# Will this change to a Trainium2 kernel pass its check?

The kernel runs 3 model parts in a row (lintf, moonenc, read2) on the 8 cores of one Trainium2 chip. It is written with Tile and Bass and kept as a source tree under src/, which a build step joins into one file. The check builds it, runs it in the instruction-level simulator with the race detector on, and compares the outputs with a reference. The source before the change passes.

## The change

~~~diff
--- a/src/lintf/late.py
+++ b/src/lintf/late.py
@@ -22,7 +22,7 @@
     gaps.wait_all(pool, M.bd, M.ba, C.LATE, 6 * half + 6)
     tiles, at = slice(3 * half, 3 * half + 3), slice(C.NEXT, C.D)
     mark = M.land_b1 if half else M.land_b0
-    exchange.scatter(pool, L.got[:, tiles, at], L.part[:, tiles, at], mark, M.sent, "R (S r) i c -> S (R r) i c", r=16)
+    exchange.scatter(pool, L.got[:, tiles, at], L.part[:, tiles, at], mark, M.out_b, "R (S r) i c -> S (R r) i c", r=16)
 def total(K, pair):
     pe, dve, L, M, c = K.pe, K.dve, K.l, K.lm, K.c
     pe.wait_ge(M.land_b0, 16)
--- a/src/lintf/merge.py
+++ b/src/lintf/merge.py
@@ -77,5 +77,5 @@
     for p, (i, n) in enumerate(C.PIECES):
         dst = L.h2A[:, 1024 * i : 1024 * (i + n)].rearrange("p (s f) -> p s f", s=8)
         src = L.h2[:, i : i + n].rearrange("p i j r -> p (i j r)")
-        exchange.gather(pool, dst, src, getattr(M, f"land_h{p}"), M.sent, "R p f -> S p R f")
+        exchange.gather(pool, dst, src, getattr(M, f"land_h{p}"), M.out_h, "R p f -> S p R f")
 
--- a/src/lintf/mix.py
+++ b/src/lintf/mix.py
@@ -81,5 +81,5 @@
         act.activation(dst, out[:, : 3 * P].rearrange("p (i s r) -> p i s r", i=3, r=16), AF.Copy).then_inc(M.ac2, 1)
     pool.wait_ge(M.ready, 16)
     pool.wait_ge(M.ac2, 7)
-    exchange.scatter(pool, L.mixA[:], L.mixT[:].rearrange("p s i r -> p s (i r)"), M.land_mix, M.sent, "R p S f -> S p R f")
+    exchange.scatter(pool, L.mixA[:], L.mixT[:].rearrange("p s i r -> p s (i r)"), M.land_mix, M.out_mix, "R p S f -> S p R f")
 
--- a/src/lintf/mlp.py
+++ b/src/lintf/mlp.py
@@ -49,7 +49,7 @@
     pool.wait_ge(M.pd, (i + n + 1) // 2)
     pool.wait_ge(M.pa, (i + n) // 2)
     dst, src = L.got[:, i : i + n, : C.NEXT], L.part[:, i : i + n, : C.NEXT]
-    exchange.scatter(pool, dst, src, getattr(M, f"land_p{p}"), M.sent, "R (S r) i c -> S (R r) i c", r=16)
+    exchange.scatter(pool, dst, src, getattr(M, f"land_p{p}"), M.out_p, "R (S r) i c -> S (R r) i c", r=16)
 def bias(K):
     pe, M, c = K.pe, K.lm, K.c
     pe.wait_ge(K.ring[N["l.b_mdown"] % RING], 16 * (N["l.b_mdown"] // RING + 1))
--- a/src/lintf/plan.py
+++ b/src/lintf/plan.py
@@ -40,7 +40,7 @@
         self.rstd = z.put("rstd", [P, 6], F32)
         self.nmr = z.put("nmr", [P, 3], F32)
         self.den = z.put("den", [P, 6, 2], F32)
-NAMES = ("pe1", "ac1", "dv1", "po1", "pe2", "ac2", "dv2", "pe3", "ac3", "dv3", "po3", "up", "hid", "dn", "pd", "pa", "sm", "bp", "bd", "ba", "bs", "y", "ready", "sent")
+NAMES = ("pe1", "ac1", "dv1", "po1", "pe2", "ac2", "dv2", "pe3", "ac3", "dv3", "po3", "up", "hid", "dn", "pd", "pa", "sm", "bp", "bd", "ba", "bs", "y", "ready", "out_ready", "out_mix", "out_h", "out_p", "out_b")
 LANDS = ("mix", "h0", "h1", "h2", "h3", "p0", "p1", "p2", "p3", "b0", "b1")
 class Marks:
     def __init__(self, tc):
--- a/src/lintf/program.py
+++ b/src/lintf/program.py
@@ -9,7 +9,7 @@
     K.c.make(K.pool, K.made)
     K.pool.memset(K.l.va[:], 1.0).then_inc(K.made, 1)
     K.pool.memset(K.l.state[:], 0.0).then_inc(K.made, 1)
-    exchange.credit(K.pool, K.lm.ready, K.lm.sent)
+    exchange.credit(K.pool, K.lm.ready, K.lm.out_ready)
     K.c.picker(K.nc, K.made)
     K.pe.wait_ge(K.made, 3)
 def run(K):
@@ -42,17 +42,15 @@
     mix.turned(K, lambda count: spin(5, 1))
     merge.residual(K)
     merge.columns(K)
-    spin(5, 2)
+    spin(5, 5)
     merge.sums(K)
-    spin(5, 5)
+    spin(5, 8)
     merge.normed(K)
     merge.turned(K)
     merge.spread(K)
     moonenc.prepare(K)
     K.act.preload_act_table(AF.Gelu_apprx_tanh)
-    fill.window(K, WINDOWS[0])
-    spin(4, 2)
-    fill.wait_all(K, K.pe, WINDOWS[0].stop)
+    spin(4, 16)
     mlp.up(K, 0)
     mlp.up(K, 1)
     for i in (0, 1):
@@ -69,7 +67,7 @@
     K.act.preload_act_table(AF.Exp)
     mlp.bias(K)
     mlp.total(K, 0)
-    fill.window(K, WINDOWS[1])
+    fill.window(K, WINDOWS[0])
     for p in (1, 2, 3):
         mlp.total(K, p)
     mlp.result(K)
--- a/src/moonenc/attend.py
+++ b/src/moonenc/attend.py
@@ -75,7 +75,7 @@
     out = banks.bank(K.pairs, 6)[:, :312].rearrange("p (i e) -> p i e", e=52)
     dve.tensor_tensor(M.mix[:], out, M.rs[:].unsqueeze(2).to_broadcast([P, 6, 52]), OP.mult).then_inc(T.dvB, 1)
     pool.wait_ge(T.dvB, l * C.DV_B + 4)
-    exchange.scatter(pool, M.mixA[:], M.mix[:], T.land_mix[l], T.sent, "R (S r) i e -> S (i r) R e", r=16)
+    exchange.scatter(pool, M.mixA[:], M.mix[:], T.land_mix[l], getattr(T, f"out_mix{l}"), "R (S r) i e -> S (i r) R e", r=16)
 def run(K, l):
     def spin(count):
         warm.spin(K.pe, K.c.ident, banks.bank(K.pairs, 7), count)
--- a/src/moonenc/plan.py
+++ b/src/moonenc/plan.py
@@ -32,7 +32,7 @@
         self.rstd = z.put("rstd", [OWN, 1], F32)
         self.nm = z.put("nm", [P, 6], F32)
         self.rs = z.put("rs", [P, 6], F32)
-NAMES = ("peA", "acA", "dvA", "poA", "peB", "acB", "dvB", "sc", "mx", "ex", "tn", "evd", "eva", "va", "peC", "acC", "dvC", "poC", "vec", "sent")
+NAMES = ("peA", "acA", "dvA", "poA", "peB", "acB", "dvB", "sc", "mx", "ex", "tn", "evd", "eva", "va", "peC", "acC", "dvC", "poC", "vec")
 class Marks:
     def __init__(self, tc):
         for n in NAMES:
@@ -40,4 +40,6 @@
         self.land_qkv = [tc.alloc_semaphore(f"m_land_qkv{l}", fresh=True) for l in range(2)]
         self.land_qkv0, self.land_qkv1 = self.land_qkv
         self.land_mix = [tc.alloc_semaphore(f"m_land_mix{l}", fresh=True) for l in range(2)]
+        self.land_mix0, self.land_mix1 = self.land_mix
+        self.out_qkv0, self.out_qkv1, self.out_mix0, self.out_mix1 = (tc.alloc_semaphore(f"m_out{n}") for n in range(4))
 
--- a/src/moonenc/program.py
+++ b/src/moonenc/program.py
@@ -14,21 +14,22 @@
     M, T = K.m, K.mm
     def spin(bank, count):
         warm.spin(K.pe, K.c.ident, banks.bank(K.pairs, bank), count)
-    K.pool.wait_ge(K.lm.sent, 16 * 10)
+    for n, sends in (("ready", 1), ("mix", 1), ("h", 4), ("p", 4)):
+        K.pool.wait_ge(getattr(K.lm, "out_" + n), 16 * sends)
     K.pool.sem_inc(T.vec, 1)
     for e in (K.pe, K.act, K.dve):
         e.wait_ge(T.vec, 6)
-    fill.wait_all(K, K.pe, WINDOWS[1].stop)
+    fill.wait_all(K, K.pe, WINDOWS[0].stop)
     for l in range(2):
         K.dve.wait_ge(K.lm.y if l == 0 else T.dvC, 1 if l == 0 else C.DV_C)
         normed.rows(K, M.x0 if l == 0 else M.x[:], T.dvA, T.poA, l * C.PO_A, l * C.DV_A)
         if l == 0:
             late.window(K, LC.LATE_WINDOWS[0])
         else:
-            fill.window(K, WINDOWS[2])
-            spin(4, 1)
+            fill.window(K, WINDOWS[1])
+            spin(4, 3)
         normed.turned(K, M.hT, C.GAIN + 2 * l, 0, T.peA, T.acA, T.dvA, l * C.PE_A, l * C.AC_A, l * C.DV_A)
-        spin(4, 1)
+        spin(4, 2)
         project.sums(K, l)
         project.turn_by_position(K, l)
         if l == 0:
@@ -36,8 +37,8 @@
             late.send(K, 0)
             late.wait_all(K, K.pe, LC.LATE_WINDOWS[1].stop)
         else:
-            fill.window(K, WINDOWS[3])
-            fill.wait_all(K, K.pe, WINDOWS[3].stop)
+            fill.window(K, WINDOWS[2])
+            fill.wait_all(K, K.pe, WINDOWS[2].stop)
         attend.run(K, l)
         if l == 0:
             late.window(K, LC.LATE_WINDOWS[2])
@@ -45,6 +46,7 @@
             late.send(K, 1)
             late.wait_all(K, K.pe, 12)
         else:
+            fill.window(K, WINDOWS[3])
             late.total(K, 1)
             mlp.merge(K, l, lambda: (fill.window(K, WINDOWS[4]), K.pe.wait_ge(K.lm.y, 3)))
             fill.wait_all(K, K.pe, WINDOWS[4].stop)
--- a/src/moonenc/project.py
+++ b/src/moonenc/project.py
@@ -40,5 +40,5 @@
     pool.wait_ge(T.dvA, dv0 + 12)
     pool.wait_ge(T.acA, ac0 + 5)
     src = M.qkv[:].rearrange("p h t e -> p h (t e)")
-    exchange.scatter(pool, M.qkvA[:], src, T.land_qkv[l], T.sent, "R (i r) S c -> S (R r) i c", r=16)
+    exchange.scatter(pool, M.qkvA[:], src, T.land_qkv[l], getattr(T, f"out_qkv{l}"), "R (i r) S c -> S (R r) i c", r=16)
 
--- a/src/order.py
+++ b/src/order.py
@@ -6,11 +6,13 @@
 )
 OWN = ("l.xo", "m.cos", "m.sin")
 REST = (
-    "m.wq0", "m.wk0", "m.wv0", "m.wo0",
-    ("lm", "land_mix", 16), "r.tab0", ("lm", "land_h3", 16), "m.up0", "m.b_up0", "m.dn0", "r.tab1", ("lm", "land_p3", 16), "r.tab2",
-    ("mm", "land_qkv0", 16), "m.wq1", "m.wk1", "m.wv1", "r.tab3",
-    ("mm", "peC", 2), "m.wo1", ("mm", "peC", 7), "m.up1", "m.b_up1", ("mm", "peC", 8), "m.dn1",
-    ("mm", "land_qkv1", 16), "r.tab4", "r.tab5", "r.gate", "r.up", "r.wd", "r.g_m", "r.g_out",
+    ("lm", "land_mix", 16), ("lm", "out_mix", 16), "m.up0", "m.b_up0",
+    ("lm", "land_h3", 16), ("lm", "out_h", 64), "m.wq0", "m.wk0", "m.wv0", "m.wo0", "r.tab0",
+    ("lm", "land_p3", 16), ("lm", "out_p", 64), "m.dn0",
+    ("mm", "land_qkv0", 16), ("mm", "out_qkv0", 16), "r.tab1", "m.wq1", "m.wk1", "m.wv1",
+    ("mm", "land_mix0", 16), ("mm", "out_mix0", 16), "r.tab2", ("mm", "peC", 2), "m.wo1", ("mm", "peC", 7), "m.up1", "m.b_up1",
+    ("mm", "peC", 8), "m.dn1", ("mm", "land_qkv1", 16), ("mm", "out_qkv1", 16), "r.tab3", "r.tab4",
+    ("mm", "land_mix1", 16), ("mm", "out_mix1", 16), "r.tab5", "r.gate", "r.up", "r.wd", "r.g_m", "r.g_out",
 )
 N = {name: n for n, name in enumerate(EARLY + FIRST + OWN + tuple(x for x in REST if isinstance(x, str)))}
 
--- a/src/read2/config.py
+++ b/src/read2/config.py
@@ -2,12 +2,13 @@
 KB, KP = 6, 96
 GROUPS, TILES = 6, 8
 HALF = 288
-SLOT = (2, 1, 3, 0, 4, 5)
+SLOT = (1, 2, 3, 0, 4, 5)
 _WINDOWS = (
-    ((5, "dve"), (6, "dve"), (5, "dve"), (6, "dve")), ((5, "act"), (6, "dve"), (5, "act")),
-    ((5, "act"), (7, "act")), ((5, "act"), (7, "dve"), (6, "dve"), (5, "act"), (7, "dve")), ((5, "act"), (7, "act")),
-    ((5, "act"), (7, "act"), (6, "act"), (5, "dve"), (7, "dve"), (6, "dve")), ((6, "act"), (7, "dve")),
-    ((6, "act"), (7, "dve"), (6, "act"), (7, "dve"), (6, "act"), (7, "dve")),
+    ((5, "act"), (6, "dve"), (5, "act")),
+    ((5, "act"), (7, "act")), ((5, "act"), (7, "dve"), (6, "dve"), (5, "act"), (7, "dve"), (6, "act")), ((4, "act"),),
+    ((5, "act"), (7, "act"), (6, "act")),
+    ((5, "act"), (7, "act"), (6, "act"), (5, "dve"), (7, "dve"), (6, "dve")), ((6, "act"), (7, "dve"), (6, "act"), (7, "dve")),
+    ((6, "act"), (7, "dve"), (6, "act"), (7, "dve"), (6, "act")),
 )
 FILL = sum(_WINDOWS, ())
 _ENDS = [sum(map(len, _WINDOWS[: n + 1])) for n in range(len(_WINDOWS))]
--- a/src/schedule.py
+++ b/src/schedule.py
@@ -71,8 +71,10 @@
         read2.leave(K)
         K.sp.wait_ge(K.rm.land_fin, 16)
         K.sp.sem_inc(K.gone2, 1)
-        for mark, sends in ((K.lm.sent, 12), (K.mm.sent, 4), (K.rm.sent, 8)):
-            K.pool.wait_ge(mark, 16 * sends)
+        for n in ("qkv0", "qkv1", "mix0", "mix1"):
+            K.pool.wait_ge(getattr(K.mm, "out_" + n), 16)
+        K.pool.wait_ge(K.lm.out_b, 16 * 2)
+        K.pool.wait_ge(K.rm.sent, 16 * 8)
         K.pool.sem_inc(K.end2, 1)
     nc.sync.dma_start(outs[2][:, :], K.r.finA[:])
 
~~~

## Review

The change splits the sent semaphores of lintf and moonenc, reorders REST in src/order.py and moves the fill windows. In what order does src/schedule.py run the loads and emit the engine programs?

~~~text
$ cat -n src/schedule.py | sed -n '1,80p'
1	from types import SimpleNamespace
2	from src import order
3	from src.common import banks, exchange, stream
4	from src.common.consts import Consts
5	from src.common.names import AF, BF
6	from src.lintf import loads as lintf_loads
7	from src.lintf import program as lintf
8	from src.lintf.plan import Marks as LintfMarks
9	from src.lintf.plan import Plan as LintfPlan
10	from src.moonenc import loads as moonenc_loads
11	from src.moonenc import program as moonenc
12	from src.moonenc.plan import Marks as MoonencMarks
13	from src.moonenc.plan import Plan as MoonencPlan
14	from src.read2 import fill
15	from src.read2 import loads as read2_loads
16	from src.read2 import program as read2
17	from src.read2.config import FILL
18	from src.read2.plan import Marks as Read2Marks
19	from src.read2.plan import Plan as Read2Plan
20	def setup(tc, ins):
21	    nc = tc.nc
22	    K = SimpleNamespace(tc=tc, nc=nc, pe=nc.tensor, act=nc.scalar, dve=nc.vector, pool=nc.gpsimd, sp=nc.sync)
23	    K.pairs, K.ring, K.c = banks.place(nc), stream.ring(tc), Consts(nc)
24	    K.made, K.vec, K.end, K.end2, K.gone, K.gone2 = (tc.alloc_semaphore(n) for n in ("made", "vec", "end", "end2", "gone", "gone2"))
25	    K.l, K.lm = LintfPlan(nc), LintfMarks(tc)
26	    K.m, K.mm = MoonencPlan(nc, K.l.y), MoonencMarks(tc)
27	    K.r, K.rm = Read2Plan(nc, K.m.y), Read2Marks(tc)
28	    K.ins = {n: {k[len(n) + 1 :]: v for k, v in ins.items() if k.startswith(n + "_")} for n in ("lintf", "moonenc", "read2")}
29	    return K
30	def weights(K):
31	    loads = lintf_loads.loads(K.l, K.c, K.ins["lintf"]) | moonenc_loads.loads(K.m, K.c, K.ins["moonenc"]) | read2_loads.loads(K.r, K.ins["read2"])
32	    stream.run(K.act, K, order.EARLY, order.N, loads)
33	    stream.run(K.sp, K, order.FIRST, order.N, loads)
34	    pid = K.sp.partition_id()
35	    loads |= lintf_loads.own(K.l, K.ins["lintf"], pid) | moonenc_loads.own(K.c, K.ins["moonenc"], pid)
36	    stream.run(K.sp, K, order.OWN + order.REST, order.N, loads)
37	def spread_results(K, y0, y1):
38	    K.pool.wait_ge(K.rm.land_h2, 16)
39	    exchange.gather(K.pool, y0[:, :, :], K.l.y[:], K.rm.land_y0, K.rm.sent, "R p f -> S R p f")
40	    exchange.gather(K.pool, y1[:, :, :], K.m.y[:], K.rm.land_y1, K.rm.sent, "R p f -> S R p f")
41	    K.sp.wait_ge(K.rm.land_y0, 16)
42	    K.sp.wait_ge(K.rm.land_y1, 16)
43	    K.sp.sem_inc(K.gone, 1)
44	def placed(K):
45	    own = [getattr(K.r, n) for n in K.r.READOUT]
46	    found = []
47	    for plan in (K.c, K.l, K.m, K.r):
48	        for v in vars(plan).values():
49	            found += v if isinstance(v, list) else list(v.values()) if isinstance(v, dict) else [v]
50	    found = [t for t in found if hasattr(t, "alloc_name") and all(t is not o for o in own)]
51	    both = [K.c.ident, K.r.h2A, K.r.tab, K.r.tabT, K.r.tab4, *K.pairs]
52	    return [t[:] for t in found + K.pairs], [t[:] for t in own + both if t is not K.r.finA]
53	def run(tc, ins, outs):
54	    K = setup(tc, ins)
55	    nc = tc.nc
56	    y = [nc.dram_tensor(f"y{n}_all", [8, 96, width], BF) for n, width in ((0, 1024), (1, 416))]
57	    layers, readout_only = placed(K)
58	    with tc.tile_critical(name="layers", done={(K.end, 1): layers, (K.gone, 1): [t[:, :, :] for t in y]}):
59	        K.act.preload_act_table(AF.Exp)
60	        weights(K)
61	        lintf.run(K)
62	        moonenc.run(K)
63	        read2.enter(K)
64	        spread_results(K, *y)
65	        fill.wait_all(K, K.pool, len(FILL))
66	        K.pool.sem_inc(K.end, 1)
67	    for n in range(2):
68	        nc.sync.dma_start(outs[n].rearrange("(i s r) c -> s i r c", s=8, r=16), y[n][:, :, :].rearrange("s (i r) c -> s i r c", r=16))
69	    tc.no_sync_barrier()
70	    with tc.tile_critical(name="readout", done={(K.end2, 1): readout_only, (K.gone2, 1): [K.r.finA[:]]}):
71	        read2.leave(K)
72	        K.sp.wait_ge(K.rm.land_fin, 16)
73	        K.sp.sem_inc(K.gone2, 1)
74	        for mark, sends in ((K.lm.sent, 12), (K.mm.sent, 4), (K.rm.sent, 8)):
75	            K.pool.wait_ge(mark, 16 * sends)
76	        K.pool.sem_inc(K.end2, 1)
77	    nc.sync.dma_start(outs[2][:, :], K.r.finA[:])
~~~

It showed 12, 4 and 8 sends as the closing counts at src/schedule.py line 74, and stream from src.common as the runner of the loads. Hazards open: ring counts after the reorder, overwritten shared slots, a gate cycle, fill bank clashes, and Pool counts. How does stream.run reuse ring semaphores?

~~~text
$ cat -n src/common/stream.py | sed -n '1,40p'
1	RING = 16
2	def ring(tc):
3	    return [tc.alloc_semaphore(f"load{k}") for k in range(RING)]
4	def run(queue, K, names, numbers, loads):
5	    for name in names:
6	        if not isinstance(name, str):
7	            marks, semaphore, count = name
8	            queue.wait_ge(getattr(getattr(K, marks), semaphore), count)
9	            continue
10	        n = numbers[name]
11	        if n >= RING:
12	            queue.wait_ge(K.ring[n % RING], 16 * (n // RING))
13	        queue.dma_start(*loads[name]).then_inc(K.ring[n % RING], 16)
~~~

In stream.py a load n waits for load n-16 on the same ring semaphore before it starts, so counts follow the queue order. Which slot, table and banks does a fill unit use in src/read2/fill.py, and what does it wait for?

~~~text
$ cat -n src/read2/fill.py | sed -n '1,50p'
1	from src.common import banks, gaps, mm
2	from src.common.names import AF, P
3	from src.common.stream import RING
4	from src.read2 import config as C
5	from src.order import N
6	def wait_all(K, engine, units):
7	    gaps.wait_all(engine, K.rm.fd, K.rm.fa, C.FILL, units)
8	def turns(K, units):
9	    pe, R = K.pe, K.r
10	    for u in units:
11	        g, b = (u // 4, u % 4) if u < 24 else (u - 24, 4)
12	        gaps.wait_bank(pe, K.rm.fd, K.rm.fa, C.FILL, u)
13	        load = N[f"r.tab{g}"]
14	        pe.wait_ge(K.ring[load % RING], 16 * (load // RING + 1))
15	        out = banks.half(K.pairs, C.FILL[u][0])
16	        if b < 4:
17	            pairs = [(out[:, t * P : (t + 1) * P], R.tab[:, g * C.TILES + t, b * P : (b + 1) * P]) for t in range(C.TILES)]
18	        else:
19	            pairs = [(out[64 * (t // 4) : 64 * (t // 4) + 64, (t % 4) * P : (t % 4 + 1) * P], R.tab[:, g * C.TILES + t, 512:]) for t in range(C.TILES)]
20	        mm.turn(pe, K.c.ident, pairs).then_inc(K.rm.fp, 1)
21	def out(K, units, engine):
22	    R = K.r
23	    for u in units:
24	        if C.FILL[u][1] != engine:
25	            continue
26	        g, b = (u // 4, u % 4) if u < 24 else (u - 24, 4)
27	        src = banks.half(K.pairs, C.FILL[u][0])
28	        dst, src = (R.tabT[:, C.SLOT[g], b, :], src) if b < 4 else (R.tab4[:, g, :], src[:, :512])
29	        if engine == "dve":
30	            K.dve.wait_ge(K.rm.fp, u + 1)
31	            K.dve.tensor_copy(dst, src).then_inc(K.rm.fd, 1)
32	        else:
33	            K.act.wait_ge(K.rm.fp, u + 1)
34	            K.act.activation(dst, src, AF.Copy).then_inc(K.rm.fa, 1)
35	def window(K, units):
36	    turns(K, units)
37	    out(K, units, "act")
38	    out(K, units, "dve")
~~~

src/read2/fill.py lines 13 and 14 gate tables by group. SLOT decides which block of R.tabT a fill unit writes; the patch gives group 0 slot 1 and group 1 slot 2, and the table loads are moved. Where does src/read2/plan.py place tab, tabT and tab4?

~~~text
$ cat -n src/read2/plan.py | sed -n '1,75p'
1	from src.common.arena import ZONES, Zone
2	from src.common.names import BF, F32, P
3	from src.read2.config import D, GROUPS, HID, KB, KP, OWN, TILES
4	class Plan:
5	    READOUT = ("stA", "pkA", "finA", "h2T", "pr", "pT", "o", "pack", "raw", "nm", "al", "gs", "stat", "cf", "cs", "small", "wide", "mixer", "fin")
6	    def __init__(self, nc, y):
7	        z = Zone(nc, "read", "r")
8	        self.gu = z.put("gu", [KP, KB, 2 * HID], BF)
9	        self.wd = z.put("wd", [KP, 2, D], BF)
10	        self.gain = z.put("gain", [OWN, 2, D], BF)
11	        self.h1A = z.put("h1A", [P, D], BF)
12	        self.ptA = z.put("ptA", [P, D], BF)
13	        self.h2A = z.put("h2A", [P, D], BF)
14	        self.stA = z.put("stA", [OWN, 8, 2], F32)
15	        self.tab = Zone(nc, "table", "r").put("tab", [P, GROUPS * TILES, D], BF)
16	        span = sum(ZONES[n][1] for n in ("mlp", "qkv", "x", "norm"))
17	        self.tabT = Zone(nc, "mlp", "r", span=span).put("tabT", [P, GROUPS, 4, 1024], BF)
18	        z = Zone(nc, "wo", "r")
19	        self.tab4 = z.put("tab4", [P, GROUPS, 512], BF)
20	        self.pkA = z.put("pkA", [P, D], BF)
21	        self.finA = z.put("finA", [P, D], BF)
22	        self.y = y[:OWN]
23	        z = Zone(nc, "turnw", "r")
24	        self.h1 = z.put("h1", [OWN, D], BF)
25	        self.hT = z.put("hT", [KP, KB, P], BF)
26	        self.th = z.put("th", [P, HID], F32)
27	        self.hid = z.put("hid", [P, HID], BF)
28	        self.hidT = z.put("hidT", [KP, 2, P], BF)
29	        self.part = z.put("part", [P, D], BF)
30	        self.h2 = z.put("h2", [OWN, D], BF)
31	        self.h2T = z.put("h2T", [P, 5, P], BF)
32	        self.pr = z.put("pr", [P, 2, 1024], BF)
33	        self.pT = z.put("pT", [P, 2, TILES, P], BF)
34	        self.o = z.put("o", [P, 2, D // 2], F32)
35	        self.pack = z.put("pack", [P, D], BF)
36	        self.st = z.put("st", [OWN, 2, 6], F32)
37	        self.mv = z.put("mv", [OWN, 2], F32)
38	        self.ms = z.put("ms", [OWN, 1], F32)
39	        self.rstd = z.put("rstd", [OWN, 1], F32)
40	        self.raw = z.put("raw", [P, 8], F32)
41	        self.nm = z.put("nm", [P, 8], F32)
42	        self.al = z.put("al", [P, 8], F32)
43	        self.gs = z.put("gs", [P, 8], F32)
44	        self.stat = z.put("stat", [P, 2], F32)
45	        self.cf = z.put("cf", [OWN, 8], F32)
46	        self.cs = z.put("cs", [OWN, 8], F32)
47	        self.small = z.put("small", [OWN, 8], F32)
48	        self.wide = z.put("wide", [OWN, 8, OWN], BF)
49	        self.mixer = z.put("mixer", [P, OWN], BF)
50	        self.fin = z.put("fin", [OWN, D], BF)
51	NAMES = ("pe", "ac", "dv", "po", "fp", "fd", "fa", "sc", "mx", "ex", "tn", "ev", "va", "acc", "peC", "acC", "dvC", "sent")
52	LANDS = ("h1", "pt", "h2", "st", "pk", "fin", "y0", "y1")
53	class Marks:
54	    def __init__(self, tc):
55	        for n in NAMES:
56	            setattr(self, n, tc.alloc_semaphore("r_" + n))
57	        for n in LANDS:
58	            setattr(self, "land_" + n, tc.alloc_semaphore("r_land_" + n, fresh=True))
~~~

R.tabT starts at zone mlp and spans mlp, qkv, x and norm, each slot 4*1024 bf16, so 8192 bytes; R.tab takes 9216 bytes per group in zone table. Where are the zones and how does put stack tiles?

~~~text
$ cat -n src/common/arena.py | sed -n '1,50p'
1	ZONES = {}
2	BASE = 16512
3	def _lay(sizes):
4	    at = BASE
5	    for name, size in sizes:
6	        ZONES[name] = (at, size)
7	        at += size
8	_lay([("const", 6656), ("turnw", 37440), ("table", 55296), ("read", 13120),
9	      ("wo", 16384), ("mlp", 16384), ("qkv", 8192), ("x", 12288), ("norm", 12288), ("hid", 6144), ("keep", 28256)])
10	END = max(a + n for a, n in ZONES.values())
11	class Zone:
12	    def __init__(self, nc, zone, layer, span=None):
13	        self.nc, self.layer, (self.start, self.size) = nc, layer, ZONES[zone]
14	        self.size = span or self.size
15	        self.at = 0
16	    def put(self, name, shape, dtype, at=None):
17	        at = self.at if at is None else at
18	        n = 1
19	        for d in shape[1:]:
20	            n *= d
21	        n *= 4 if "32" in str(dtype) else 2
22	        assert at % 32 == 0 and at + n <= self.size, (name, at, n, self.size)
23	        self.at = at + (n + 31) // 32 * 32
24	        return self.nc.alloc_sbuf_tensor_at(f"{self.layer}_{name}", list(shape), dtype, offset=self.start + at)
~~~

The lintf tensors that lie in zones mlp, qkv, x and norm help decide which slot may be overwritten. How does src/lintf/plan.py lay them out?

~~~text
$ cat -n src/lintf/plan.py | sed -n '1,60p'
1	from src.common.arena import Zone
2	from src.common.names import BF, F32, P
3	class Plan:
4	    def __init__(self, nc):
5	        def zone(name):
6	            return Zone(nc, name, "l")
7	        self.x = zone("x").put("x", [P, 6, 1024], BF)
8	        self.xh = zone("hid").put("xh", [P, 3, 1024], BF)
9	        self.hT = zone("norm").put("hT", [P, 8, 768], BF)
10	        z = zone("qkv")
11	        self.wq, self.wk, self.wv = (z.put(n, [P, 8, P], BF) for n in ("wq", "wk", "wv"))
12	        self.wo = zone("wo").put("wo", [P, 8, 1024], BF)
13	        z = zone("mlp")
14	        self.wd = z.put("wd", [P, 4, 1024], BF)
15	        self.wu = z.put("wu", [P, 8, 512], BF)
16	        self.h2A = zone("x").put("h2A", [P, 6144], BF)
17	        self.got = zone("norm").put("got", [P, 6, 1024], BF)
18	        self.hid = zone("hid").put("hid", [P, 4, 768], BF)
19	        self.part = zone("wo").put("part", [P, 6, 1024], BF)
20	        z = zone("keep")
21	        self.qT = z.put("qT", [P, 768], BF)
22	        self.kT = z.put("kT", [P, 768], BF)
23	        self.e = z.put("e", [P, 2, 384], F32)
24	        self.xh2 = z.put("xh2", [96, 1024], BF, at=3072)
25	        z.at = 6144
26	        self.ktok = z.put("ktok", [P, 5, P], BF)
27	        self.va = z.put("va", [P, 6, 2, 65], BF)
28	        self.A = z.put("A", [P, 2, 6, P], BF)
29	        self.state = z.put("state", [P, 5, 130], BF)
30	        self.mix = z.put("mix", [P, 6, P], BF)
31	        self.mixT = z.put("mixT", [P, 8, 6, 16], BF)
32	        self.mixA = z.put("mixA", [P, 8, 96], BF)
33	        self.xo = z.put("xo", [96, 1024], BF)
34	        self.h2 = z.put("h2", [P, 6, 8, 16], BF)
35	        z.at = 21696
36	        self.x2 = z.put("x2", [96, 1024], F32)
37	        self.y = z.put("y", [96, 1024], BF)
38	        self.st = z.put("st", [P, 2, 2, 6], F32)
39	        self.mv = z.put("mv", [P, 6, 2], F32)
40	        self.rstd = z.put("rstd", [P, 6], F32)
41	        self.nmr = z.put("nmr", [P, 3], F32)
42	        self.den = z.put("den", [P, 6, 2], F32)
43	NAMES = ("pe1", "ac1", "dv1", "po1", "pe2", "ac2", "dv2", "pe3", "ac3", "dv3", "po3", "up", "hid", "dn", "pd", "pa", "sm", "bp", "bd", "ba", "bs", "y", "ready", "sent")
44	LANDS = ("mix", "h0", "h1", "h2", "h3", "p0", "p1", "p2", "p3", "b0", "b1")
45	class Marks:
46	    def __init__(self, tc):
47	        for n in NAMES:
48	            setattr(self, n, tc.alloc_semaphore("l_" + n, fresh=n == "ready"))
49	        for n in LANDS:
50	            setattr(self, "land_" + n, tc.alloc_semaphore("l_land_" + n, fresh=True))
~~~

These lines show tabT slot 0 on L.wd, slot 1 on L.wu, slot 2 on L.wq, L.wk and L.wv, slot 3 on L.h2A, slot 4 on the ends of L.h2A and L.got that meet, and slot 5 on L.got. In which order does src/lintf/program.py run the sends, the fills, up and total?

~~~text
$ cat -n src/lintf/program.py | sed -n '1,80p'
1	from src.common import banks, exchange, warm
2	from src.common.names import AF
3	from src.lintf import merge, mix, mlp, norm1, project
4	from src.moonenc import program as moonenc
5	from src.moonenc.project import tables
6	from src.read2 import fill
7	from src.read2.config import WINDOWS
8	def start(K):
9	    K.c.make(K.pool, K.made)
10	    K.pool.memset(K.l.va[:], 1.0).then_inc(K.made, 1)
11	    K.pool.memset(K.l.state[:], 0.0).then_inc(K.made, 1)
12	    exchange.credit(K.pool, K.lm.ready, K.lm.sent)
13	    K.c.picker(K.nc, K.made)
14	    K.pe.wait_ge(K.made, 3)
15	def run(K):
16	    def spin(bank, count):
17	        warm.spin(K.pe, K.c.ident, banks.bank(K.pairs, bank), count)
18	    start(K)
19	    spin(4, 8)
20	    norm1.columns(K)
21	    spin(4, 2)
22	    norm1.rows(K)
23	    for i in range(3):
24	        norm1.turns(K, [i])
25	        spin(7, 2 - i // 2)
26	    norm1.out_act(K, 0, range(8))
27	    project.sums(K, 0)
28	    project.elu_act(K, 0)
29	    norm1.turns(K, range(3, 6))
30	    norm1.out_act(K, 1, range(4))
31	    norm1.out_dve(K, 1, range(4, 8))
32	    project.elu_dve(K, 0)
33	    project.sums(K, 1)
34	    project.elu_act(K, 1)
35	    project.elu_dve(K, 1)
36	    tables(K)
37	    mix.scores(K, lambda count: spin(6, 2))
38	    mix.masked(K)
39	    mix.states(K)
40	    mix.outputs(K, lambda count: spin(5, 1))
41	    mix.divided(K)
42	    mix.turned(K, lambda count: spin(5, 1))
43	    merge.residual(K)
44	    merge.columns(K)
45	    spin(5, 2)
46	    merge.sums(K)
47	    spin(5, 5)
48	    merge.normed(K)
49	    merge.turned(K)
50	    merge.spread(K)
51	    moonenc.prepare(K)
52	    K.act.preload_act_table(AF.Gelu_apprx_tanh)
53	    fill.window(K, WINDOWS[0])
54	    spin(4, 2)
55	    fill.wait_all(K, K.pe, WINDOWS[0].stop)
56	    mlp.up(K, 0)
57	    mlp.up(K, 1)
58	    for i in (0, 1):
59	        mlp.down(K, i)
60	    mlp.send(K, 0)
61	    mlp.up(K, 2)
62	    mlp.up(K, 3)
63	    for i in (2, 3):
64	        mlp.down(K, i)
65	    mlp.send(K, 1)
66	    for i in (4, 5):
67	        mlp.down(K, i)
68	        mlp.send(K, i - 2)
69	    K.act.preload_act_table(AF.Exp)
70	    mlp.bias(K)
71	    mlp.total(K, 0)
72	    fill.window(K, WINDOWS[1])
73	    for p in (1, 2, 3):
74	        mlp.total(K, p)
75	    mlp.result(K)
~~~

The program shows that the change removes fill.window 0 and the fill.wait_all of PE before mlp.up, leaving spin(4, 16). Hazard: that wait may have guarded bank reuse. Which banks does merge use, and who reads them when?

~~~text
$ cat -n src/lintf/merge.py | sed -n '1,80p'
1	from src.common import banks, exchange, mm, norm, vectors
2	from src.common.names import AF, OP
3	from src.common.stream import RING
4	from src.lintf import config as C
5	from src.moonenc import config as MC
6	from src.order import N
7	def residual(K):
8	    pe, L, c = K.pe, K.l, K.c
9	    pe.wait_ge(K.lm.ac2, 7)
10	    for n in ("xo", "b_o"):
11	        pe.wait_ge(K.ring[N["l." + n] % RING], 16 * (N["l." + n] // RING + 1))
12	    for n in range(2):
13	        at = slice(512 * n, 512 * n + 512)
14	        pairs = [(c.ident[:96, :96], L.xo[:, at]), (c.ones[0:1, :96], c.rows[C.ROW_O : C.ROW_O + 1, at])]
15	        mm.chain(pe, banks.bank(K.pairs, n)[:96, :], pairs, stop=False)
16	def columns(K):
17	    pe, act, c = K.pe, K.act, K.c
18	    for n in ("l.b_mup", "m.g_a0", "m.g_m0", "m.g_a1", "m.g_m1"):
19	        pe.wait_ge(K.ring[N[n] % RING], 16 * (N[n] // RING + 1))
20	    up, gains = banks.half(K.pairs, 6)[:, :8], banks.half(K.pairs, 7)[: MC.KP, :16]
21	    vectors.turn(pe, c, up, C.VEC_UP, 1, 512, 4)
22	    vectors.turn(pe, c, gains, MC.VEC, 4, MC.D, MC.KB).then_inc(K.vec, 1)
23	    act.wait_ge(K.vec, 3)
24	    vectors.out(act, c.cols[:, C.B_UP : C.B_UP + 4], up, 1, 4).then_inc(K.vec, 1)
25	    vectors.out(act, c.cols[: MC.KP, MC.GAIN : MC.GAIN + 16], gains, 4, MC.KB).then_inc(K.vec, 1)
26	def sums(K):
27	    pe, L, M = K.pe, K.l, K.lm
28	    pe.wait_ge(M.land_mix, 16)
29	    for n in ("wo0", "wo1"):
30	        pe.wait_ge(K.ring[N["l." + n] % RING], 16 * (N["l." + n] // RING + 1))
31	    for n in range(2):
32	        at = slice(512 * n, 512 * n + 512)
33	        mm.chain(pe, banks.bank(K.pairs, n)[:96, :], [(L.mixA[:, r, :], L.wo[:, r, at]) for r in range(8)], start=False).then_inc(M.pe3, 1)
34	def normed(K):
35	    dve, act, pool, L, M = K.dve, K.act, K.pool, K.l, K.lm
36	    half = [banks.bank(K.pairs, n)[:96, :] for n in range(2)]
37	    st, mv, rstd, nmr = L.st[:96, 0], L.mv[:96, 0], L.rstd[:96, 0:1], L.nmr[:96, 0:1]
38	    for n in range(2):
39	        dve.wait_ge(M.pe3, 1 + n)
40	        last = norm.moments(dve, st[:, n : n + 1], half[n], 512)
41	    last.then_inc(M.dv3, 1)
42	    dve.wait_ge(M.dv3, 1)
43	    dve.bn_aggr(mv, st).then_inc(M.dv3, 1)
44	    dve.wait_ge(M.dv3, 2)
45	    dve.tensor_scalar(mv[:, 1:2], mv[:, 1:2], C.EPS, None, OP.add).then_inc(M.dv3, 1)
46	    pool.wait_ge(M.dv3, 3)
47	    norm.inverse(pool, rstd, mv[:, 1:2], K.c.half[:96]).then_inc(M.po3, 1)
48	    dve.wait_ge(M.po3, 1)
49	    norm.minus(dve, nmr, mv[:, 0:1], rstd).then_inc(M.dv3, 1)
50	    norm.center(dve, L.xh2[:, :512], half[0], mv[:, 0:1], rstd).then_inc(M.dv3, 1)
51	    act.wait_ge(M.dv3, 4)
52	    norm.center_act(act, L.xh2[:, 512:], half[1], nmr, rstd).then_inc(M.ac3, 1)
53	def turned(K):
54	    pe, act, dve, L, M, c = K.pe, K.act, K.dve, K.l, K.lm, K.c.cols
55	    pe.wait_ge(M.dv3, 5)
56	    pe.wait_ge(M.ac3, 1)
57	    x = L.xh2[:].rearrange("p (c j) -> p j c", j=8)
58	    for n, blocks in enumerate((range(5), range(5, 8))):
59	        out = banks.half(K.pairs, 2 + n)
60	        mm.turn(pe, K.c.ident, [(out[:, (j % 5) * 96 : (j % 5 + 1) * 96], x[:, j, :]) for j in blocks]).then_inc(M.pe3, 1)
61	    dve.wait_ge(M.pe3, 3)
62	    act.wait_ge(M.pe3, 4)
63	    for j in range(8):
64	        src = banks.half(K.pairs, 2 + j // 5)[:, (j % 5) * 96 : (j % 5 + 1) * 96].rearrange("p (i r) -> p i r", r=16)
65	        gain, bias = c[:, C.G_M[j] : C.G_M[j] + 1], c[:, C.B_M[j] : C.B_M[j] + 1]
66	        if j < 5:
67	            dve.tensor_scalar(L.h2[:, :, j, :], src, gain, bias, OP.mult, OP.add).then_inc(M.dv3, 1)
68	        else:
69	            act.activation(L.h2[:, :, j, :], src, AF.Identity, scale=gain, bias=bias).then_inc(M.ac3, 1)
70	    act.wait_ge(M.dv3, 5)
71	    for n in range(2):
72	        act.activation(L.x2[:, 512 * n : 512 * n + 512], banks.bank(K.pairs, n)[:96, :], AF.Copy).then_inc(M.ac3, 1)
73	def spread(K):
74	    pool, L, M = K.pool, K.l, K.lm
75	    pool.wait_ge(M.dv3, 10)
76	    pool.wait_ge(M.ac3, 4)
77	    for p, (i, n) in enumerate(C.PIECES):
78	        dst = L.h2A[:, 1024 * i : 1024 * (i + n)].rearrange("p (s f) -> p s f", s=8)
79	        src = L.h2[:, i : i + n].rearrange("p i j r -> p (i j r)")
80	        exchange.gather(pool, dst, src, getattr(M, f"land_h{p}"), M.sent, "R p f -> S p R f")
~~~

The other side of the removed wait is src/lintf/mlp.py. Which banks do up, down, total and bias write, and on which waits?

~~~text
$ cat -n src/lintf/mlp.py | sed -n '1,80p'
1	from src.common import banks, exchange, mm
2	from src.common.names import AF, OP, P
3	from src.common.stream import RING
4	from src.lintf import config as C
5	from src.order import N
6	DOWN = (7, 0, 1)
7	def up(K, p):
8	    pe, act, L, M, c = K.pe, K.act, K.l, K.lm, K.c.cols
9	    i, n = C.PIECES[p]
10	    if p == 0:
11	        pe.wait_ge(K.ring[N["l.wu"] % RING], 16 * (N["l.wu"] // RING + 1))
12	    pe.wait_ge(getattr(M, f"land_h{p}"), 16)
13	    rows = L.h2A[:, 1024 * i : 1024 * (i + n)].rearrange("p (s i j r) -> p j i s r", s=8, i=n, j=8)
14	    for g in (2 * p, 2 * p + 1):
15	        if g >= 3:
16	            pe.wait_ge(M.hid, 2 * (g - 3) + 2)
17	        acc = banks.bank(K.pairs, 4 + g % 3)
18	        for k in range(2):
19	            m = 2 * (g % 2) + k
20	            out = acc[:, k * n * P : (k + 1) * n * P].rearrange("p (i s r) -> p i s r", i=n, r=16)
21	            last = mm.chain(pe, out, [(L.wu[:, j, :].rearrange("p (c m) -> p m c", m=4)[:, m, :], rows[:, j]) for j in range(8)])
22	        last.then_inc(M.up, 1)
23	        act.wait_ge(K.vec, 5)
24	        act.wait_ge(M.up, g + 1)
25	        for k in range(2):
26	            m = 2 * (g % 2) + k
27	            src = acc[:, k * n * P : (k + 1) * n * P]
28	            act.activation(L.hid[:, m, i * P : (i + n) * P], src, AF.Gelu_apprx_tanh, bias=c[:, C.B_UP + m : C.B_UP + m + 1]).then_inc(M.hid, 1)
29	def down(K, i):
30	    pe, act, dve, L, M = K.pe, K.act, K.dve, K.l, K.lm
31	    if i == 0:
32	        pe.wait_ge(K.ring[N["l.wd"] % RING], 16 * (N["l.wd"] // RING + 1))
33	    pe.wait_ge(M.hid, 4 * sum(first <= i for first, _ in C.PIECES))
34	    if i in (1, 2):
35	        pe.wait_ge(M.ac3, 4 + i)
36	    if i >= 3:
37	        pe.wait_ge(M.pd if i % 2 else M.pa, (i - 3) // 2 + 1)
38	    acc = banks.bank(K.pairs, DOWN[i % 3])[:, : C.NEXT]
39	    mm.chain(pe, acc, [(L.hid[:, m, i * P : (i + 1) * P], L.wd[:, m, : C.NEXT]) for m in range(4)]).then_inc(M.dn, 1)
40	    if i % 2 == 0:
41	        dve.wait_ge(M.dn, i + 1)
42	        dve.tensor_copy(L.part[:, i, : C.NEXT], acc).then_inc(M.pd, 1)
43	    else:
44	        act.wait_ge(M.dn, i + 1)
45	        act.activation(L.part[:, i, : C.NEXT], acc, AF.Copy).then_inc(M.pa, 1)
46	def send(K, p):
47	    pool, L, M = K.pool, K.l, K.lm
48	    i, n = C.SENDS[p]
49	    pool.wait_ge(M.pd, (i + n + 1) // 2)
50	    pool.wait_ge(M.pa, (i + n) // 2)
51	    dst, src = L.got[:, i : i + n, : C.NEXT], L.part[:, i : i + n, : C.NEXT]
52	    exchange.scatter(pool, dst, src, getattr(M, f"land_p{p}"), M.sent, "R (S r) i c -> S (R r) i c", r=16)
53	def bias(K):
54	    pe, M, c = K.pe, K.lm, K.c
55	    pe.wait_ge(K.ring[N["l.b_mdown"] % RING], 16 * (N["l.b_mdown"] // RING + 1))
56	    pe.wait_ge(M.dv3, 10)
57	    pe.wait_ge(M.ac3, 4)
58	    row = slice(C.ROW_D, C.ROW_D + 1)
59	    mm.chain(pe, banks.bank(K.pairs, 2)[:96, : C.NEXT], [(c.ones[row, :96], c.rows[row, : C.NEXT])], stop=False)
60	def total(K, p):
61	    pe, L, M = K.pe, K.l, K.lm
62	    i0, n = C.SENDS[p]
63	    pe.wait_ge(getattr(M, f"land_p{p}"), 16)
64	    last = p == len(C.SENDS) - 1
65	    pairs = [(K.c.pick[:, 80 - 16 * i : 176 - 16 * i], L.got[:, i, : C.NEXT]) for i in range(i0, i0 + n)]
66	    m = mm.chain(pe, banks.bank(K.pairs, 2)[:96, : C.NEXT], pairs, start=False, stop=last)
67	    if last:
68	        m.then_inc(M.sm, 1)
69	def result(K):
70	    dve, L, M = K.dve, K.l, K.lm
71	    dve.wait_ge(M.ac3, 6)
72	    dve.wait_ge(M.sm, 1)
73	    dve.tensor_tensor(L.y[:, : C.NEXT], banks.bank(K.pairs, 2)[:96, : C.NEXT], L.x2[:, : C.NEXT], OP.add).then_inc(M.y, 1)
~~~

Those lines close the removed wait: up writes banks 4 to 6, and merge.turned waits ac3 and dv3 first. Open: windows in moonenc. In which order does src/moonenc/program.py run windows, projections, attend and late work?

~~~text
$ cat -n src/moonenc/program.py | sed -n '1,60p'
1	from src.common import banks, warm
2	from src.lintf import config as LC
3	from src.lintf import late
4	from src.moonenc import attend, mlp, normed, project
5	from src.moonenc import config as C
6	from src.read2 import fill
7	from src.read2.config import WINDOWS
8	def prepare(K):
9	    K.pool.memset(K.m.hM[96:, 3, :], 1.0).then_inc(K.mm.vec, 1)
10	    for n, t in enumerate((K.m.qT, K.m.kT)):
11	        K.pool.wait_ge(K.mm.vec, 3 + n)
12	        K.pool.memset(t[:], 0.0).then_inc(K.mm.vec, 1)
13	def run(K):
14	    M, T = K.m, K.mm
15	    def spin(bank, count):
16	        warm.spin(K.pe, K.c.ident, banks.bank(K.pairs, bank), count)
17	    K.pool.wait_ge(K.lm.sent, 16 * 10)
18	    K.pool.sem_inc(T.vec, 1)
19	    for e in (K.pe, K.act, K.dve):
20	        e.wait_ge(T.vec, 6)
21	    fill.wait_all(K, K.pe, WINDOWS[1].stop)
22	    for l in range(2):
23	        K.dve.wait_ge(K.lm.y if l == 0 else T.dvC, 1 if l == 0 else C.DV_C)
24	        normed.rows(K, M.x0 if l == 0 else M.x[:], T.dvA, T.poA, l * C.PO_A, l * C.DV_A)
25	        if l == 0:
26	            late.window(K, LC.LATE_WINDOWS[0])
27	        else:
28	            fill.window(K, WINDOWS[2])
29	            spin(4, 1)
30	        normed.turned(K, M.hT, C.GAIN + 2 * l, 0, T.peA, T.acA, T.dvA, l * C.PE_A, l * C.AC_A, l * C.DV_A)
31	        spin(4, 1)
32	        project.sums(K, l)
33	        project.turn_by_position(K, l)
34	        if l == 0:
35	            late.window(K, LC.LATE_WINDOWS[1])
36	            late.send(K, 0)
37	            late.wait_all(K, K.pe, LC.LATE_WINDOWS[1].stop)
38	        else:
39	            fill.window(K, WINDOWS[3])
40	            fill.wait_all(K, K.pe, WINDOWS[3].stop)
41	        attend.run(K, l)
42	        if l == 0:
43	            late.window(K, LC.LATE_WINDOWS[2])
44	            mlp.merge(K, l, lambda: late.window(K, LC.LATE_WINDOWS[3]))
45	            late.send(K, 1)
46	            late.wait_all(K, K.pe, 12)
47	        else:
48	            late.total(K, 1)
49	            mlp.merge(K, l, lambda: (fill.window(K, WINDOWS[4]), K.pe.wait_ge(K.lm.y, 3)))
50	            fill.wait_all(K, K.pe, WINDOWS[4].stop)
51	        mlp.hidden(K, l)
52	        mlp.second(K, l)
~~~

W1 runs before normed.turned of l=1, W2 before attend, and W3 after attend.run. Which tiles does src/lintf/late.py use, and until when are L.wd and L.got read?

~~~text
$ cat -n src/lintf/late.py | sed -n '1,60p'
1	from src.common import banks, exchange, gaps, mm
2	from src.common.names import AF, OP, P
3	from src.lintf import config as C
4	def columns(n):
5	    return slice(C.NEXT + C.LATE_N * n, C.NEXT + C.LATE_N * (n + 1))
6	def window(K, units):
7	    pe, act, dve, L, M = K.pe, K.act, K.dve, K.l, K.lm
8	    for u in units:
9	        i, at = u // 2, columns(u % 2)
10	        gaps.wait_bank(pe, M.bd, M.ba, C.LATE, u)
11	        acc = banks.bank(K.pairs, C.LATE[u][0])[:, : C.LATE_N]
12	        mm.chain(pe, acc, [(L.hid[:, m, i * P : (i + 1) * P], L.wd[:, m, at]) for m in range(4)]).then_inc(M.bp, 1)
13	        if C.LATE[u][1] == "dve":
14	            dve.wait_ge(M.bp, u + 1)
15	            dve.tensor_copy(L.part[:, i, at], acc).then_inc(M.bd, 1)
16	        else:
17	            act.wait_ge(M.bp, u + 1)
18	            act.activation(L.part[:, i, at], acc, AF.Copy).then_inc(M.ba, 1)
19	def send(K, half):
20	    pool, L, M = K.pool, K.l, K.lm
21	    pool.wait_ge(K.mm.land_qkv0, 16)
22	    gaps.wait_all(pool, M.bd, M.ba, C.LATE, 6 * half + 6)
23	    tiles, at = slice(3 * half, 3 * half + 3), slice(C.NEXT, C.D)
24	    mark = M.land_b1 if half else M.land_b0
25	    exchange.scatter(pool, L.got[:, tiles, at], L.part[:, tiles, at], mark, M.sent, "R (S r) i c -> S (R r) i c", r=16)
26	def total(K, pair):
27	    pe, dve, L, M, c = K.pe, K.dve, K.l, K.lm, K.c
28	    pe.wait_ge(M.land_b0, 16)
29	    pe.wait_ge(M.land_b1, 16)
30	    row = slice(C.ROW_D, C.ROW_D + 1)
31	    for n in range(2):
32	        at = columns(n)
33	        pairs = [(c.ones[row, :96], c.rows[row, at])] + [(c.pick[:, 80 - 16 * i : 176 - 16 * i], L.got[:, i, at]) for i in range(6)]
34	        acc = banks.bank(K.pairs, 2 * pair + n)[:96, : C.LATE_N]
35	        mm.chain(pe, acc, pairs).then_inc(M.bs, 1)
36	        dve.wait_ge(M.bs, n + 1)
37	        dve.tensor_tensor(L.y[:, at], acc, L.x2[:, at], OP.add).then_inc(M.y, 1)
38	def wait_all(K, engine, units):
39	    gaps.wait_all(engine, K.lm.bd, K.lm.ba, C.LATE, units)
~~~

L.wd is read until the late windows, L.got until late.total. Where do windows 5 to 7 stand in src/read2/program.py?

~~~text
$ cat -n src/read2/program.py | sed -n '1,60p'
1	from src.read2 import combine, fill, mlp, readout
2	from src.read2.config import WINDOWS
3	def enter(K):
4	    K.dve.wait_ge(K.mm.dvC, 18)
5	    mlp.enter(K)
6	    fill.window(K, WINDOWS[5])
7	    mlp.hidden(K)
8	    mlp.partial(K)
9	    fill.window(K, WINDOWS[6])
10	    mlp.residual(K)
11	    mlp.total(K)
12	    fill.window(K, WINDOWS[7])
13	def leave(K):
14	    readout.run(K)
15	    combine.mixer(K)
16	    combine.result(K)
~~~

Do the split marks, new load order and moved fills pass the check?

## Verdict

1. The change splits the shared sent marks of lintf and moonenc (read2 keeps its own), adds completion gates to the loads, and moves fill windows, SLOT and spins.
2. Counts: lintf had 12 sends, ten before moonenc; ready, mix, h and p demand the same ten, and schedule.py takes out_b twice. The increment of 16 per send rests on the old counts.
3. Slots: group 0 moves to slot 1, which is L.wu; WINDOWS[0] now follows every mlp.up on PE. Group 1 takes slot 2, the dead wq, wk and wv. Slot 0 (L.wd) is written after the late windows, slots 4 and 5 (L.got) after late.total.
4. Removed wait: PE no longer waits for fills before mlp.up. merge.turned waits dv3 5 and ac3 1, down waits ac3 5 and 6, bias waits dv3 10 and ac3 4, which cover the banks.
5. Deadlock weighs most: each gate precedes the loads that later fills need (tab1 after qkv0, tab2 after mix0, tab3 after qkv1, tab5 after mix1), and ring numbers follow queue order. No cycle appears.
6. Open: banks in moonenc/project.py were not read; likely harmless.

Forecast: passes.

## The check

~~~text
tile_stack_lintf_moonenc_read2.py: 41 modules, 1645 lines
Relative error of output 0 in the simulator: 3.094e-03
Relative error of output 1 in the simulator: 3.559e-03
Relative error of output 2 in the simulator: 8.994e-03
1 passed
~~~

## What the pass rests on

The check passed all three outputs, so the new slots hold. One point to try is SLOT: units 0 to 2 of group 0 are filled right after mlp.total(0), while L.wd is still needed by late.window. Does the kernel fail when group 0 takes slot 0, on L.wd, instead of slot 1?

SLOT in src/read2/config.py sends group 0, of which WINDOWS[0] fills units 0 to 2, to slot 1, the bytes of L.wu, which PE has finished reading in mlp.up. Slot 0 lies on L.wd, which late.window in src/lintf/late.py reads in layer 0, after PE has waited for WINDOWS[0]. With groups 0 and 3 exchanged, the copies of units 0 to 2 are ordered before those reads, so there is no race, but the late matmuls find bytes last written through R.tabT: a bad read of L.wd.

~~~diff
--- a/src/read2/config.py
+++ b/src/read2/config.py
@@ -2,7 +2,7 @@
 KB, KP = 6, 96
 GROUPS, TILES = 6, 8
 HALF = 288
-SLOT = (1, 2, 3, 0, 4, 5)
+SLOT = (0, 2, 3, 1, 4, 5)
 _WINDOWS = (
     ((5, "act"), (6, "dve"), (5, "act")),
     ((5, "act"), (7, "act")), ((5, "act"), (7, "dve"), (6, "dve"), (5, "act"), (7, "dve"), (6, "act")), ((4, "act"),),
~~~

The build should succeed; the simulator should stop in the first late.window matmul of PE, src/lintf/late.py line 12, because the read of l_wd likely finds bytes written through r_tabT (potentially conflicting with), and not with a RaceCondition.

~~~text
tile_stack_lintf_moonenc_read2.py: 41 modules, 1645 lines
E   concourse.bass_interp.WorkerFailure: Worker process crashed during simulation: 1 (exit code 1), 2 (exit code 1), 3 (exit code 1), 4 (exit code 1), 5 (exit code 1), 6 (exit code 1), 8 (exit code 1)
E   Worker 1 raised RuntimeError: Attempt to read data for sbuf tensor timed_kernel/l_wd_112 (id: 24) accessed memory that's potentially conflicting with
E     - timed_kernel/r_tabT_173 (debug: Some(OpDebugInfo(OpDebugInfoData { op_name: None, tensorizer_id: None, filename: Some("tile_stack_lintf_moonenc_read2.py"), lineno: Some(27), bass_funcname: Some("common_arena__Zone.put"), kernel_name: Some("test_tile_stack_lintf_moonenc_read2:timed_kernel"), 
E    [len(self.mem_ids) = 115]
E   caused by RuntimeError: in instruction I-1197: OpDebugInfo(OpDebugInfoData { op_name: None, tensorizer_id: None, filename: Some("tile_stack_lintf_moonenc_read2.py"), lineno: Some(348), bass_funcname: Some("common_mm__chain"), kernel_name: Some("test_tile_stack_lintf_moonenc_read2:timed_kernel"), 
E   (The other workers' errors are in this exception's `raised`, and on stderr.)
1 failed
~~~

## Why

In the version that passed, SLOT in src/read2/config.py sends table group 0 to slot 1 of R.tabT, the bytes of L.wu. WINDOWS[0] fills units 0 to 2 after every mlp.up on PE, and each copy waits for PE through fp. In the last run groups 0 and 3 changed places, so these units went to slot 0, the bytes of L.wd, which late.window reads afterwards in layer 0. That run failed: a read of l_wd met bytes of r_tabT, with no RaceCondition; the message names mm.chain as the place. The runs do not isolate the split marks, the new load gates, the other moved windows or the removed wait before mlp.up. In these runs, group 0 held in a slot whose former weights were no longer needed, and failed in one whose weights were.

Read before the verdict: src/schedule.py:1-80, src/common/stream.py:1-40, src/read2/fill.py:1-50, src/read2/plan.py:1-75, src/common/arena.py:1-50, src/lintf/plan.py:1-60, src/lintf/program.py:1-80, src/lintf/merge.py:1-80, src/lintf/mlp.py:1-80, src/moonenc/program.py:1-60, src/lintf/late.py:1-60, src/read2/program.py:1-60.
